# Will this change to a Trainium2 kernel pass its check?

The kernel runs 3 model parts in a row (siglip, confl, internlm) on the 8 cores of one Trainium2 chip. It is written with Tile and Bass and kept as a source tree under src/, which a build step joins into one file. The check builds it, runs it in the instruction-level simulator with the race detector on, and compares the outputs with a reference. The source before the change passes.

## The change

~~~diff
--- a/src/common/exchange.py
+++ b/src/common/exchange.py
@@ -10,7 +10,4 @@
     nc.gpsimd.remote_sem_update_broadcast(s.hello, s.sent, release=[])
 def sent(nc, s):
     nc.gpsimd.wait_ge(s.sent, 16 * s.sends)
-def window(nc, s):
-    sent(nc, s)
-    nc.gpsimd.nop().then_inc(s.window, 1)
 
--- a/src/common/sems.py
+++ b/src/common/sems.py
@@ -3,7 +3,7 @@
 vec_in1 vec_in2 vec_in3 qk_pe qk_dve qk_act v_pe
 v_act v_dve res_pe h1_act h1_dve vec_in cst_dve vec_pe vec_dve rot_pe rot_dve
 rot_act tab_pe tab_dve norm_in row_in glu_pe glu_act glu_dve cv_pe cv_dve cv_tr
-cv_act sent window sent0 il_rms il_new il_pt norm_in2 y2_pe y2_act kt_pe kt_act il_pe il_dve il_act il_sq fold_dve il_fold
+cv_act sent sent0 il_rms il_new il_pt norm_in2 y2_pe y2_act kt_pe kt_act il_pe il_dve il_act il_sq fold_dve il_fold
 fold_pe fold_w fold_k hand_pe y_dve""".split()
 HALVES = ["own_pe", "own_dve", "own_act", "res_in"]
 REMOTE = ["gat0", "gat1", "sct00", "sct01", "sct10", "sct11", "conv", "yout0", "yout1", "yout2", "last", "free", "hello", "rms"]
--- a/src/prologue.py
+++ b/src/prologue.py
@@ -36,46 +36,45 @@
     splan.load_rows(nc, a, stream, ins)
     cplan.load_rows(nc, a, stream, ins)
 def bulk(nc, a, s, stream, ins, rows, pid):
-    window = lambda n: nc.sync.wait_ge(s.window, n)
+    wait = lambda sem, n: nc.sync.wait_ge(sem, ARRIVE * n)
     keys = lambda *r: iplan.keys(nc.sync, a, stream, ins, range(*r))
     values = lambda *r: iplan.values(nc.sync, a, stream, ins, range(*r))
-    nc.sync.wait_ge(s.gat[1], ARRIVE)
+    wait(s.gat[1], 1)
     splan.load_rest(nc, a, s, stream, ins)
     cplan.load_first(nc, a, stream, ins)
+    cplan.load(nc, a, stream, ins, cplan.WO)
+    cplan.load(nc, a, stream, ins, cplan.PW2)
     nc.sync.wait_ge(s.vec_pe, 4)
-    nc.sync.wait_ge(s.sct[1][1], ARRIVE)
+    wait(s.sct[1][1], 1)
     keys(0, 1)
-    window(1)
+    wait(s.gat[1], 2)
     cplan.norms(nc, a, s, rows)
-    window(2)
-    cplan.load(nc, a, stream, ins, cplan.WQ)
-    cplan.load(nc, a, stream, ins, cplan.WO)
+    wait(s.sct[0][1], 2)
     keys(1, 3)
     values(2, 3)
-    window(3)
+    wait(s.sct[1][1], 2)
+    cplan.load(nc, a, stream, ins, cplan.WQ)
     keys(3, 5)
-    values(3, 4)
-    window(4)
-    keys(5, 7)
-    cplan.load(nc, a, stream, ins, cplan.PW2)
-    values(4, 5)
-    window(5)
+    wait(s.sct[0][1], 3)
+    keys(5, 6)
+    wait(s.gat[1], 4)
     cplan.load_gated(nc, a, s, ins, pid)
     iplan.weights(nc.sync, a, stream, ins)
-    values(2)
-    values(5, 6)
-    window(6)
+    values(0, 2)
+    wait(s.sct[1][1], 4)
+    keys(6, 7)
+    wait(s.gat[1], 5)
+    cplan.load_last(nc.sync, a, stream, ins, cplan.F2UP)
+    values(3, 4)
+    wait(s.conv, 1)
     keys(7, 8)
-    window(7)
-    cplan.load_last(nc.sync, a, stream, ins, cplan.F2UP)
-    values(6, 7)
-    window(8)
+    wait(s.sct[1][1], 5)
     cplan.load_last(nc.sync, a, stream, ins, cplan.F2DOWN)
-    window(9)
+    wait(s.sct[1][1], 6)
+    values(4, 5)
+    wait(s.gat[1], 7)
     iplan.last(nc.sync, a, stream, ins)
-    window(10)
-    values(7, 8)
-    window(11)
+    values(5, 8)
 def columns(nc, a, s, vs, vt, vc):
     ps = a.f32(7, vs.w)
     nc.tensor.wait_ge(s.col_act, 1)
--- a/src/schedule.py
+++ b/src/schedule.py
@@ -20,7 +20,6 @@
 def blocks(nc, a, s, stream, vs, vc, full):
     S, C = (lambda n: a["vecS"][:, vs.col[n] :]), (lambda n: a["vecC"][:, vc.col[n] :])
     C1 = lambda n: C(n)[:, 0:1]
-    window = lambda: exchange.window(nc, s)
     key = lambda c: keys.chunk(nc, a, s, stream, c, (4, 7))
     got = lambda h, k, factor, seeded=False: chain.collect(nc, a, s, h, k, factor, seeded)
     take = lambda h: chain.handover(nc, a, s, h, 1, 288)
@@ -38,7 +37,6 @@
     schain.settle(nc, a, s, 1)
     own.launch(nc, a, s, 1, 0, 288)
     own.save(nc, a, s, 1, 0, 288)
-    window()
     warm(nc, a, 7, 4)
     up_bias = a["vecS"][:, vs.col["b_up"] : vs.col["b_up"] + 4], S("b_up_t")
     sff.up(nc, a, s, stream, 0, up_bias, {})
@@ -46,10 +44,8 @@
     tables.expand(nc, a, s, stream, a["taps"])
     cqkv.clear(nc, a, s)
     sff.down(nc, a, s, stream, 0, {})
-    window()
     sff.up(nc, a, s, stream, 1, up_bias, {3: lambda: take(0), 4: lambda: go(0, 1, 0)})
     sff.down(nc, a, s, stream, 1, {1: lambda: out(0, 1)})
-    window()
     table(nc, a, ACT.Silu, 1)
     tables.turn(nc, a, s)
     warm(nc, a, 3, 4)
@@ -57,7 +53,6 @@
     down1 = lambda h, hooks: ff.down(nc, a, s, stream, h, "f1", 10 + 4 * h, (24 + 4 * h, 20 + 4 * h, 4), cplan.F1DOWN, hooks)
     up1(0, {2: lambda: take(1), 3: lambda: go(1, 1, 0)})
     down1(0, {0: lambda: out(1, 1)})
-    window()
     nc.tensor.wait_ge(s.tab_dve, 3)
     key(0)
     nc.tensor.wait_ge(s.up_act, 14)
@@ -74,7 +69,6 @@
     warm(nc, a, 10, 0)
     cqkv.project(nc, a, s, stream, 0, 4, C1)
     out(1, 2)
-    window()
     cqkv.rotate(nc, a, s, 0)
     warm(nc, a, 4, 5)
     cqkv.project(nc, a, s, stream, 1, 4, C1)
@@ -83,7 +77,6 @@
     keep(1, 2)
     outputs.send(nc, s, s.yout0, *((full[0], a[f"y0_{h}"][:, :], h) for h in range(2)))
     attn.run(nc, a, s, stream, 8, 4, (32, 28, 4), 3)
-    window()
     table(nc, a, ACT.Sigmoid, 3)
     go(0, 3, 2)
     out(0, 3)
@@ -92,7 +85,6 @@
     got(1, 3, 1.0, True)
     go(1, 3, 2)
     out(1, 3)
-    window()
     keep(1, 3)
     for b in range(4):
         mlp.free(nc, s, b)
@@ -103,7 +95,6 @@
     table(nc, a, ACT.Silu, 4)
     nc.tensor.wait_ge(s.kt_act, 6)
     conv.taps(nc, a, s)
-    window()
     iqkv.angles(nc, a)
     for c in (3, 4):
         keys.chunk(nc, a, s, stream, c, (2, 3))
@@ -113,7 +104,6 @@
     conv.norm(nc, a, s, C1)
     for j, h in enumerate((1, 0)):
         conv.project(nc, a, s, stream, h, (40 + 4 * j, 32 + 2 * j, 8 + 2 * j), {})
-    window()
     nc.tensor.wait_ge(s.cv_dve, 4)
     for h in (1, 0):
         got(h, 4, 1.0, True)
@@ -122,7 +112,6 @@
         for c in (5, 6) if h else ():
             key(c)
         keep(h, 4)
-    window()
     warm(nc, a, 7, 2)
     up2 = lambda j, h, hooks: ff.up(nc, a, s, stream, h, "f2", 18 + 4 * j, 6, C("b_f2up"), cplan.F2UP, hooks)
     down2 = lambda j, h, hooks, later=None: ff.down(nc, a, s, stream, h, "f2", 18 + 4 * j, (48 + 4 * j, 36 + 4 * j, 12), cplan.F2DOWN, hooks, later)
@@ -130,7 +119,6 @@
         iqkv.fold(nc, a, s, stream, C(f"ilm_g{t}"), t)
     up2(0, 1, {})
     down2(0, 1, {})
-    window()
     own.seed(nc, a, s, 1, 5, 256)
     up2(1, 0, {2: lambda: got(1, 5, 0.5, True)})
     def last_norm():
~~~

## Review

The diff removes the window semaphore and makes the sync-engine loads in bulk of src/prologue.py wait on arrival semaphores gat, sct and conv. What does the present source of src/prologue.py set up around bulk, and which loads appear there?

~~~text
$ cat -n src/prologue.py | sed -n '1,80p'
1	from src.common import consts, exchange, vectors
2	from src.common.exchange import ARRIVE
3	from src.confl import plan as cplan
4	from src.internlm import plan as iplan
5	from src.siglip import entry, qkv
6	from src.siglip import plan as splan
7	def first(nc, a, s, stream, ins, vs, vc, vt, rows):
8	    pid = nc.scalar.partition_id()
9	    entry.load(nc, a, s, ins, pid)
10	    splan.vectors(vs, ins)
11	    vectors.load(nc.sync, vs, a["rowS"], s.vec_in, slice(splan.FIRST))
12	    splan.load(nc, a, stream, ins)
13	    consts.make(nc, a, s)
14	    exchange.prepare(nc, s)
15	    cplan.norm_rows(nc, s, ins, rows)
16	    cplan.vectors(vc, vt, ins)
17	    iplan.vectors(vc, vt, ins)
18	    cplan.vectors_pid(vc, ins, pid)
19	    vectors.load(nc.sync, vs, a["rowS"], s.vec_in1, slice(splan.FIRST, None))
20	    vectors.load(nc.sync, vt, a["rowT"], s.vec_in3)
21	    vectors.load(nc.sync, vc, a["rowC"], s.vec_in2, slice(-cplan.PIDS))
22	    vectors.load(nc.scalar, vc, a["rowC"], s.vec_in2, slice(-cplan.PIDS, None))
23	    here = nc.sync.partition_id()
24	    nc.tensor.wait_ge(s.con_dve, 1)
25	    return here
26	def first_columns(nc, a, s, vs):
27	    ps = a.f32(7, vs.w)
28	    vectors.columns(nc, a, vs, a["rowS"], ps, (s.vec_in, 16 * splan.FIRST), s.vec_pe, slice(0, 18))
29	    nc.scalar.wait_ge(s.vec_pe, 1)
30	    nc.scalar.copy(a["biasA"][:, :], ps[:, 0:9])
31	    nc.scalar.copy(a["gainA"][:, :], ps[:, 9:18]).then_inc(s.col_act, 1)
32	def small(nc, a, s, stream, ins):
33	    for eng in (nc.scalar, nc.gpsimd):
34	        eng.wait_ge(s.gat[1], ARRIVE)
35	    splan.load_norm(nc, a, s, ins)
36	    splan.load_rows(nc, a, stream, ins)
37	    cplan.load_rows(nc, a, stream, ins)
38	def bulk(nc, a, s, stream, ins, rows, pid):
39	    window = lambda n: nc.sync.wait_ge(s.window, n)
40	    keys = lambda *r: iplan.keys(nc.sync, a, stream, ins, range(*r))
41	    values = lambda *r: iplan.values(nc.sync, a, stream, ins, range(*r))
42	    nc.sync.wait_ge(s.gat[1], ARRIVE)
43	    splan.load_rest(nc, a, s, stream, ins)
44	    cplan.load_first(nc, a, stream, ins)
45	    nc.sync.wait_ge(s.vec_pe, 4)
46	    nc.sync.wait_ge(s.sct[1][1], ARRIVE)
47	    keys(0, 1)
48	    window(1)
49	    cplan.norms(nc, a, s, rows)
50	    window(2)
51	    cplan.load(nc, a, stream, ins, cplan.WQ)
52	    cplan.load(nc, a, stream, ins, cplan.WO)
53	    keys(1, 3)
54	    values(2, 3)
55	    window(3)
56	    keys(3, 5)
57	    values(3, 4)
58	    window(4)
59	    keys(5, 7)
60	    cplan.load(nc, a, stream, ins, cplan.PW2)
61	    values(4, 5)
62	    window(5)
63	    cplan.load_gated(nc, a, s, ins, pid)
64	    iplan.weights(nc.sync, a, stream, ins)
65	    values(2)
66	    values(5, 6)
67	    window(6)
68	    keys(7, 8)
69	    window(7)
70	    cplan.load_last(nc.sync, a, stream, ins, cplan.F2UP)
71	    values(6, 7)
72	    window(8)
73	    cplan.load_last(nc.sync, a, stream, ins, cplan.F2DOWN)
74	    window(9)
75	    iplan.last(nc.sync, a, stream, ins)
76	    window(10)
77	    values(7, 8)
78	    window(11)
79	def columns(nc, a, s, vs, vt, vc):
80	    ps = a.f32(7, vs.w)
~~~

bulk is lines 38 to 78: lines 42 and 46 use ARRIVE, whose value those lines do not give, and windows 1 to 10 gate most loads, with window(11) last and no load of bulk behind it. What do src/common/exchange.py's functions increment and wait on, and what is ARRIVE?

~~~text
$ cat -n src/common/exchange.py | sed -n '1,60p'
1	ARRIVE = 16
2	def gather(nc, s, out, src, sem):
3	    s.sends += 1
4	    return nc.gpsimd.remote_dma_broadcast_einops(out, src, remote_sem=sem, local_sem=s.sent, repeat="R p f -> S p R f")
5	def scatter(nc, s, out, src, sem):
6	    s.sends += 1
7	    return nc.gpsimd.remote_dma_broadcast_einops(out, src, remote_sem=sem, local_sem=s.sent, rearrange="R (S i) u f -> S (R i) u f")
8	def prepare(nc, s):
9	    s.sends += 1
10	    nc.gpsimd.remote_sem_update_broadcast(s.hello, s.sent, release=[])
11	def sent(nc, s):
12	    nc.gpsimd.wait_ge(s.sent, 16 * s.sends)
13	def window(nc, s):
14	    sent(nc, s)
15	    nc.gpsimd.nop().then_inc(s.window, 1)
~~~

ARRIVE is 16; the window wait is a gpsimd wait for the sent count followed by an increment. How does src/schedule.py order the rounds, the stream readers and the window increments?

~~~text
$ cat -n src/schedule.py | sed -n '1,80p'
1	from concourse import mybir
2	from src import prologue
3	from src.common import exchange, mlp, outputs, own, plan, vectors
4	from src.common.arena import Arena
5	from src.common.exchange import ARRIVE
6	from src.common.sems import Sems
7	from src.common.stream import Stream
8	from src.common.warm import table, warm
9	from src.confl import attn, chain, conv, ff, tables
10	from src.confl import plan as cplan
11	from src.confl import qkv as cqkv
12	from src.internlm import keys, mix, scores, spread
13	from src.internlm import qkv as iqkv
14	from src.siglip import attn as sattn
15	from src.siglip import chain as schain
16	from src.siglip import ff as sff
17	from src.siglip import start
18	ACT = mybir.ActivationFunctionType
19	BF = mybir.dt.bfloat16
20	def blocks(nc, a, s, stream, vs, vc, full):
21	    S, C = (lambda n: a["vecS"][:, vs.col[n] :]), (lambda n: a["vecC"][:, vc.col[n] :])
22	    C1 = lambda n: C(n)[:, 0:1]
23	    window = lambda: exchange.window(nc, s)
24	    key = lambda c: keys.chunk(nc, a, s, stream, c, (4, 7))
25	    got = lambda h, k, factor, seeded=False: chain.collect(nc, a, s, h, k, factor, seeded)
26	    take = lambda h: chain.handover(nc, a, s, h, 1, 288)
27	    go = lambda h, k, n: chain.settle(nc, a, s, h, k, n)
28	    out = lambda h, k: own.launch(nc, a, s, h, k, 256)
29	    keep = lambda h, k: own.save(nc, a, s, h, k, 256)
30	    sattn.run(nc, a, s, stream)
31	    table(nc, a, ACT.Gelu_apprx_tanh, 0)
32	    warm(nc, a, 5, 4)
33	    schain.settle(nc, a, s, 0)
34	    own.launch(nc, a, s, 0, 0, 288)
35	    own.save(nc, a, s, 0, 0, 288)
36	    schain.collect(nc, a, s, 1)
37	    warm(nc, a, 4, 4)
38	    schain.settle(nc, a, s, 1)
39	    own.launch(nc, a, s, 1, 0, 288)
40	    own.save(nc, a, s, 1, 0, 288)
41	    window()
42	    warm(nc, a, 7, 4)
43	    up_bias = a["vecS"][:, vs.col["b_up"] : vs.col["b_up"] + 4], S("b_up_t")
44	    sff.up(nc, a, s, stream, 0, up_bias, {})
45	    tables.loaded(nc, s, stream)
46	    tables.expand(nc, a, s, stream, a["taps"])
47	    cqkv.clear(nc, a, s)
48	    sff.down(nc, a, s, stream, 0, {})
49	    window()
50	    sff.up(nc, a, s, stream, 1, up_bias, {3: lambda: take(0), 4: lambda: go(0, 1, 0)})
51	    sff.down(nc, a, s, stream, 1, {1: lambda: out(0, 1)})
52	    window()
53	    table(nc, a, ACT.Silu, 1)
54	    tables.turn(nc, a, s)
55	    warm(nc, a, 3, 4)
56	    up1 = lambda h, hooks: ff.up(nc, a, s, stream, h, "f1", 10 + 4 * h, 3, C("b_f1up"), cplan.F1UP, hooks)
57	    down1 = lambda h, hooks: ff.down(nc, a, s, stream, h, "f1", 10 + 4 * h, (24 + 4 * h, 20 + 4 * h, 4), cplan.F1DOWN, hooks)
58	    up1(0, {2: lambda: take(1), 3: lambda: go(1, 1, 0)})
59	    down1(0, {0: lambda: out(1, 1)})
60	    window()
61	    nc.tensor.wait_ge(s.tab_dve, 3)
62	    key(0)
63	    nc.tensor.wait_ge(s.up_act, 14)
64	    warm(nc, a, 9, 0)
65	    up1(1, {2: lambda: got(0, 2, 0.5), 3: lambda: go(0, 2, 1)})
66	    down1(1, {})
67	    nc.gpsimd.wait_ge(s.sct[1][1], ARRIVE * 3)
68	    out(0, 2)
69	    own.seed(nc, a, s, 1, 2, 256)
70	    key(1)
71	    got(1, 2, 0.5, True)
72	    go(1, 2, 1)
73	    nc.tensor.wait_ge(s.kt_act, 4)
74	    warm(nc, a, 10, 0)
75	    cqkv.project(nc, a, s, stream, 0, 4, C1)
76	    out(1, 2)
77	    window()
78	    cqkv.rotate(nc, a, s, 0)
79	    warm(nc, a, 4, 5)
80	    cqkv.project(nc, a, s, stream, 1, 4, C1)
~~~

What does the rest of src/schedule.py do after the rotate step, and where do its remaining window increments stand among the rounds?

~~~text
$ cat -n src/schedule.py | sed -n '81,160p'
81	    table(nc, a, ACT.Exp, 2)
82	    cqkv.rotate(nc, a, s, 1)
83	    keep(1, 2)
84	    outputs.send(nc, s, s.yout0, *((full[0], a[f"y0_{h}"][:, :], h) for h in range(2)))
85	    attn.run(nc, a, s, stream, 8, 4, (32, 28, 4), 3)
86	    window()
87	    table(nc, a, ACT.Sigmoid, 3)
88	    go(0, 3, 2)
89	    out(0, 3)
90	    key(2)
91	    keep(0, 3)
92	    got(1, 3, 1.0, True)
93	    go(1, 3, 2)
94	    out(1, 3)
95	    window()
96	    keep(1, 3)
97	    for b in range(4):
98	        mlp.free(nc, s, b)
99	    warm(nc, a, 5, 2)
100	    conv.glu(nc, a, s, stream, 0, 5, C1)
101	    warm(nc, a, 4, 2)
102	    conv.glu(nc, a, s, stream, 1, 5, C1)
103	    table(nc, a, ACT.Silu, 4)
104	    nc.tensor.wait_ge(s.kt_act, 6)
105	    conv.taps(nc, a, s)
106	    window()
107	    iqkv.angles(nc, a)
108	    for c in (3, 4):
109	        keys.chunk(nc, a, s, stream, c, (2, 3))
110	    for h in range(2):
111	        own.seed(nc, a, s, h, 4, 256)
112	    nc.tensor.wait_ge(s.kt_act, 10)
113	    conv.norm(nc, a, s, C1)
114	    for j, h in enumerate((1, 0)):
115	        conv.project(nc, a, s, stream, h, (40 + 4 * j, 32 + 2 * j, 8 + 2 * j), {})
116	    window()
117	    nc.tensor.wait_ge(s.cv_dve, 4)
118	    for h in (1, 0):
119	        got(h, 4, 1.0, True)
120	        go(h, 4, 3)
121	        out(h, 4)
122	        for c in (5, 6) if h else ():
123	            key(c)
124	        keep(h, 4)
125	    window()
126	    warm(nc, a, 7, 2)
127	    up2 = lambda j, h, hooks: ff.up(nc, a, s, stream, h, "f2", 18 + 4 * j, 6, C("b_f2up"), cplan.F2UP, hooks)
128	    down2 = lambda j, h, hooks, later=None: ff.down(nc, a, s, stream, h, "f2", 18 + 4 * j, (48 + 4 * j, 36 + 4 * j, 12), cplan.F2DOWN, hooks, later)
129	    for t in range(2):
130	        iqkv.fold(nc, a, s, stream, C(f"ilm_g{t}"), t)
131	    up2(0, 1, {})
132	    down2(0, 1, {})
133	    window()
134	    own.seed(nc, a, s, 1, 5, 256)
135	    up2(1, 0, {2: lambda: got(1, 5, 0.5, True)})
136	    def last_norm():
137	        own.average(nc, a, s, 1, 5)
138	        chain.final(nc, a, s, 1, 5)
139	        spread.turn(nc, a, s)
140	    def last_factor():
141	        spread.average(nc, a, s)
142	        spread.factor(nc, a, s)
143	    rest = []
144	    last_norm()
145	    down2(1, 0, {2: last_factor}, rest)
146	    spread.launch(nc, a, s)
147	    key(7)
148	    mix.residual(nc, a, s)
149	    nc.gpsimd.wait_ge(s.gat[1], ARRIVE * 7)
150	    for send in rest:
151	        send()
152	    mix.scatter(nc, a, s)
153	    warm(nc, a, 9, 0)
154	def tail(nc, a, s, full):
155	    outputs.send(nc, s, s.yout1, (full[2], a["y1_1"][:, :], 0))
156	    table(nc, a, ACT.Exp, 5)
157	    iqkv.project(nc, a, s, 7)
158	    iqkv.rotate(nc, a, s)
159	    scores.cached(nc, a, s, lambda: (own.seed(nc, a, s, 0, 5, 256), own.total(nc, a, s, 0, 5, 256)))
160	    scores.softmax(nc, a, s, lambda: own.add(nc, a, s, 0, 5, 256, 0.5))
~~~

Some of the loads in bulk go through cplan, imported from src/confl/plan.py. Into which tiles do load, load_first, load_gated, load_last and norms write, and on which engine and semaphore?

~~~text
$ cat -n src/confl/plan.py | sed -n '1,80p'
1	from concourse import bass
2	from src.confl.config import TAPS
3	(F1UP, F1DOWN, WQ, WK, WV, WO, COS, SIN, B_F1, B_O, PW2, B_PW2, B_F2, F2UP, F2DOWN) = range(20, 35)
4	PIDS = 2
5	ROW = {"b_f1down": (B_F1, 4), "b_o": (B_O, 5), "b_pw2": (B_PW2, 6), "b_f2down": (B_F2, 7)}
6	NORM = ("f1", "a", "c", "f2", "out")
7	def vectors(vec, row, ins):
8	    g = lambda n: ins[f"confl_{n}"]
9	    for n in ("b_f1up", "b_f2up"):
10	        vec.add(n, g(n), 4)
11	    for n in ("b_q", "b_k", "b_v", "g_dw", "b_dw"):
12	        vec.add(n, g(n))
13	    row.add("taps", g("taps").rearrange("j c -> (j c)"), 1, TAPS)
14	def vectors_pid(vec, ins, pid):
15	    for i, n in enumerate(("b_u", "b_gate")):
16	        vec.add(n, ins["confl_b_pw1"][bass.ds(pid * 128 + 1024 * i, 128)])
17	def rows(w, k):
18	    return w.rearrange("(p c) n -> p c n", c=k)
19	def load_first(nc, a, stream, ins):
20	    for i, n, k in ((F1UP, "f1up", 8), (F1DOWN, "f1down", 4)):
21	        stream.load(nc.sync, i, a[f"cw_{n}"][:, :, :], rows(ins[f"confl_w_{n}"], k))
22	def load(nc, a, stream, ins, which):
23	    g = lambda n: ins[f"confl_{n}"]
24	    put = lambda i, out, in_: stream.load(nc.sync, i, out, in_)
25	    if which == WQ:
26	        for i, n in enumerate("qkv"):
27	            put(WQ + i, a["cw_qkv"][:, i, :, :], rows(g(f"w_{n}"), 8))
28	    else:
29	        name = {WO: "o", PW2: "pw2"}[which]
30	        put(which, a[f"cw_{name}"][:, :, :], rows(g(f"w_{name}"), 1))
31	def load_rows(nc, a, stream, ins):
32	    for n, (i, k) in ROW.items():
33	        stream.load(nc.scalar, i, a["brow"][:, k, 0:256], ins[f"confl_{n}"].rearrange("(g w) -> g w", g=4))
34	    for i, n in enumerate(("cos", "sin")):
35	        stream.load(nc.scalar, COS + i, a["cs"][:, i, :, :], ins[f"confl_{n}"].rearrange("(p t) e -> p t e", t=4))
36	def load_gated(nc, a, s, ins, pid):
37	    for i in range(2):
38	        src = rows(ins["confl_w_pw1"], 8)[:, :, bass.ds(pid * 128 + 1024 * i, 128)]
39	        nc.sync.dma_start(out=a["cw_pw1"][:, i, :, :], in_=src).then_inc(s.pw_in, 16)
40	def norm_rows(nc, s, ins, rows):
41	    for i, n in enumerate(NORM):
42	        for j in range(2):
43	            nc.gpsimd.dma_start(out=rows[2 * i + j, :], in_=ins["confl_" + ("g_", "b_")[j] + n]).then_inc(s.row_in, 16)
44	def norms(nc, a, s, rows):
45	    nc.sync.wait_ge(s.row_in, 160)
46	    for g in range(4):
47	        src = rows[:, 256 * g : 256 * g + 256].unsqueeze(0).broadcast_to([32, 10, 256])
48	        nc.sync.dma_start(out=a["normL"][32 * g : 32 * g + 32, :, :], in_=src).then_inc(s.norm_in2, 16)
49	def load_last(eng, a, stream, ins, which):
50	    name, k = ("f2up", 8) if which == F2UP else ("f2down", 4)
51	    stream.load(eng, which, a[f"cw_{name}"][:, :, :], rows(ins[f"confl_w_{name}"], k))
~~~

The loads in bulk also go through iplan, imported from src/internlm/plan.py. Into which tiles do keys, values, weights and last write?

~~~text
$ cat -n src/internlm/plan.py | sed -n '1,80p'
1	KEY = range(40, 48)
2	VAL = range(50, 58)
3	W = range(60, 66)
4	WO = 66
5	KB, KQ, VB = 16, 8, 32
6	def vectors(vec, row, ins):
7	    for t in range(2):
8	        vec.add(f"ilm_g{t}", ins["internlm_g_a"][1024 * t : 1024 * t + 1024], 8)
9	    for n in ("cos", "sin"):
10	        row.add(n, ins[f"internlm_{n}"][0, :], starts=(0, 64))
11	def keys(eng, a, stream, ins, chunks):
12	    src = ins["internlm_k_past"].rearrange("(c b) k (q r) e -> c (b k q) (r e)", b=KB, q=KQ)
13	    for c in chunks:
14	        stream.load(eng, KEY[c], a["kTc"][:, KB * c : KB * c + KB, :].rearrange("p b e -> p (b e)"), src[c, :, :])
15	def values(eng, a, stream, ins, chunks):
16	    for c in chunks:
17	        src = ins["internlm_v_past"][KB * c : KB * c + KB].rearrange("(n z) k (p x) e -> z p (n k) (x e)", z=2, x=2)
18	        part, lo = divmod(KB * c, VB)
19	        for z in range(2):
20	            out = a[f"v{part}"][64 * z : 64 * z + 64, lo // 2 : lo // 2 + KB // 2, :, :].rearrange("p n x e -> p n (x e)")
21	            stream.load(eng, VAL[c] + 100 * (1 - z), out, src[z])
22	def weights(eng, a, stream, ins):
23	    for i, n in enumerate("qkv"):
24	        for t in range(2):
25	            src = ins[f"internlm_w_{n}"][1024 * t : 1024 * t + 1024, :].rearrange("(p c) n -> p c n", c=8)
26	            stream.load(eng, W[2 * i + t], a[f"iw_{n}"][:, 8 * t : 8 * t + 8, :], src)
27	def last(eng, a, stream, ins):
28	    stream.load(eng, WO, a["iw_o"][:, :, :], ins["internlm_w_o"].rearrange("(k p) n -> p k n", p=128))
~~~

The plan files name the destinations kTc, v0 to v3, the cw_ and the iw_ tiles. Which tiles share bytes with them in src/common/plan.py?

~~~text
$ cat -n src/common/plan.py | sed -n '1,80p'
1	from concourse import mybir
2	BF, F = mybir.dt.bfloat16, mybir.dt.float32
3	SLAB = 208896
4	def chain(o, end, *items):
5	    out = {}
6	    for name, dtype, *shape in items:
7	        n = 4 if dtype == F else 2
8	        for s in shape[1:]:
9	            n *= s
10	        out[name] = (o, shape, dtype)
11	        o += -(-n // 32) * 32
12	    assert o <= end, (items[0][0], o, end)
13	    return out
14	def constants():
15	    yield chain(0, 2176, ("ident", BF, 128, 128), ("sel", BF, 128, 2, 32), ("gsum", F, 128, 128), ("selg", BF, 4, 128),
16	                ("perm", BF, 128, 128), ("fold", F, 128, 32), ("ident32", F, 128, 128), ("junk", F, 128, 8), ("ones", F, 128, 1), ("parity", F, 128, 2))
17	    yield chain(208352, 208896, ("ones1", F, 1, 128), ("eps", F, 1, 2, 2))
18	    yield chain(2176, 11072, ("biasA", BF, 128, 9), ("gainA", F, 128, 9), ("vecS", F, 128, 64),
19	                ("vecC", F, 128, 64), ("taps", F, 128, 17), ("brow", BF, 4, 8, 288), ("qkvb", F, 128, 6))
20	def owner():
21	    both = lambda name, dtype, n: ((name + "0", dtype, 128, n), (name + "1", dtype, 128, n))
22	    yield chain(11072, 22528, ("xown", F, 128, 2, 288), *both("xn", BF, 288), *both("tmp", F, 288),
23	                *both("hsend", BF, 288), ("st", F, 128, 2, 6), ("mv", F, 128, 2, 2), ("tot", F, 128, 2, 4), ("nw", F, 128, 2, 8),
24	                *both("y0_", BF, 288), *both("y1_", BF, 256), ("y2", BF, 128, 256),
25	                ("selh", BF, 128, 2, 32), ("selgh", BF, 4, 128))
26	def exchange():
27	    both = lambda name, *shape: ((name + "0", BF, *shape), (name + "1", BF, *shape))
28	    yield chain(22528, 55296, *both("hall", 128, 8, 288), *both("part", 128, 2, 1152), *both("recv", 128, 2, 1152), *both("hid", 128, 5, 256))
29	    yield chain(50176, 55296, ("y2all", BF, 128, 8, 256))
30	    yield chain(31744, 40960, ("h1", BF, 128, 9, 512))
31	    yield chain(50176, 55296, ("x64", BF, 64, 1152))
32	def scratch():
33	    yield chain(55296, 67776, ("qT", BF, 128, 2, 512), ("kT", BF, 128, 2, 512), ("V", BF, 128, 4, 144), ("P", BF, 128, 3, 512),
34	                ("PT", BF, 128, 2, 512), ("mixT", BF, 128, 2, 512), ("sm", F, 128, 4, 4))
35	    yield chain(55296, 67776, ("rowS", BF, 1, 5632))
36	    yield chain(67776, 86272, ("cs", BF, 128, 2, 4, 32), ("cexp", BF, 128, 8, 128), ("cosT", BF, 128, 512), ("sinT", BF, 128, 512),
37	                ("swap", BF, 128, 128), ("diag", BF, 128, 15, 128), ("uT", BF, 128, 526), ("qraw", BF, 128, 512), ("kraw", BF, 128, 512),
38	                ("vraw", BF, 128, 2, 256), ("rt", F, 128, 2, 256), ("sig", F, 128, 2, 256), ("cst", F, 128, 4, 6), ("cmv", F, 128, 4, 2),
39	                ("csq", F, 128, 2, 4), ("ctot", F, 128, 2, 4), ("cstall", F, 128, 8, 8), ("cn", BF, 128, 4, 128))
40	    yield chain(68288, 70336, ("inverse", BF, 128, 3, 128))
41	    yield chain(67776, 86272, ("it1", F, 128, 256), ("it2", F, 128, 128), ("rot", F, 128, 128), ("prod", F, 128, 256), ("vT", BF, 128, 128),
42	                ("vN", BF, 128, 128), ("qI", BF, 128, 128, 2), ("sT", F, 128, 256), ("im", F, 128, 6), ("isum", F, 128, 10),
43	                ("iP", F, 128, 2, 129), ("iPz", BF, 128, 2, 2, 2, 64), ("idiag", BF, 128, 2, 128), ("iPT", BF, 128, 2, 64, 2, 2), ("mixI", BF, 128, 2, 128), ("y2o", BF, 128, 256),
44	                ("rms1", F, 128, 1), ("rms", F, 128, 1), ("rscale", F, 128, 1))
45	def weights():
46	    yield chain(86272, 94464, ("normS", BF, 128, 2, 288), ("normL", BF, 128, 10, 256))
47	    yield chain(94880, 128480, ("sw_qkv", BF, 128, 3, 9, 144), ("sw_o", BF, 128, 2, 1152), ("sw_up", BF, 128, 9, 538), ("sw_down", BF, 128, 5, 1152))
48	    yield chain(94464, 102656, ("v0", BF, 128, 16, 2, 128))
49	    yield chain(102656, 110848, ("v1", BF, 128, 16, 2, 128))
50	    yield chain(112096, 128480, ("v2", BF, 128, 16, 2, 128), ("v3", BF, 128, 16, 2, 128))
51	    yield chain(128480, 175584, ("cw_f1up", BF, 128, 8, 512), ("cw_f1down", BF, 128, 4, 1024), ("cw_qkv", BF, 128, 3, 8, 128), ("cw_o", BF, 128, 1, 1024),
52	                ("cw_pw1", BF, 128, 2, 8, 128), ("cw_pw2", BF, 128, 1, 1024), ("cw_f2up", BF, 128, 8, 512), ("cw_f2down", BF, 128, 4, 1024))
53	    yield chain(128480, 144864, ("iw_q", BF, 128, 16, 256), ("iw_k", BF, 128, 16, 128), ("iw_v", BF, 128, 16, 128))
54	    yield chain(144864, 153056, ("iw_o", BF, 128, 16, 256))
55	    yield chain(175584, SLAB, ("kTc", BF, 128, 128, 128))
56	    yield chain(191968, 208352, ("rowT", BF, 1, 2048), ("sg_qkv", BF, 128, 3, 9, 144))
57	    yield chain(175584, 191968, ("rowC", BF, 1, 4096))
58	def tables():
59	    for part in (constants, owner, exchange, scratch, weights):
60	        yield from part()
~~~

Lines 48 to 55 of src/common/plan.py place iw_q, iw_k, iw_v and iw_o from 128480 on, in the same span as the cw_ tiles, and place v0, v1, v2, v3 and kTc at 94464 to 128480 and from 175584. src/schedule.py shows rounds launched through own. Which counts of round k does src/common/own.py wait for, on which engine, and where is the gather?

~~~text
$ cat -n src/common/own.py | sed -n '1,80p'
1	from concourse import mybir
2	from src.common import exchange
3	from src.common.exchange import ARRIVE
4	from src.common.rsqrt import rsqrt1
5	ALU = mybir.AluOpType
6	BANK = 5
7	BIAS = (0, 1, 4, 5, 6, 7)
8	DIRECT = ((0, 3, 4), (0, 2, 3, 4, 5))
9	HALVED = (2, 5)
10	def place(a, h, k, W):
11	    return a.f32(BANK + h, W) if k in DIRECT[h] else a["xown"][:, h, 0:W]
12	def ones(a, h, k):
13	    return (a["selh"], a["selgh"]) if k in DIRECT[h] and k in HALVED else (a["sel"], a["selg"])
14	def stat(a, h):
15	    return a.bank[BANK + h][:, 500:502]
16	def epsilon(nc, a, h, k, first):
17	    return nc.tensor.matmul(stat(a, h), a["ones1"][:, :], a["eps"][:, int(k > 0), :], start=first, stop=False, skip_group_check=True)
18	def seed(nc, a, s, h, k, W):
19	    t, ps, direct = nc.tensor, a.f32(BANK + h, W), k in DIRECT[h]
20	    t.wait_ge(s.own_dve[h], 2 * k + 2)
21	    t.wait_ge(s.own_act[h], sum(j < k for j in DIRECT[h]))
22	    if direct:
23	        t.matmul(ps, a["ident32"][:, :], a["xown"][:, h, 0:W], start=True, stop=False, skip_group_check=True)
24	    epsilon(nc, a, h, k, not direct)
25	    t.matmul(ps, ones(a, h, k)[1][:, :], a["brow"][:, BIAS[k], 0:W], start=False, stop=False, skip_group_check=True)
26	def total(nc, a, s, h, k, W):
27	    t, ps, recv, sel = nc.tensor, a.f32(BANK + h, W), a[f"recv{h}"], ones(a, h, k)[0]
28	    for u in range(2):
29	        t.wait_ge(s.sct[h][u], ARRIVE * (k + 1))
30	        for g in range(4):
31	            i = t.matmul(ps[32 * g : 32 * g + 32, :], sel[:, u, :], recv[:, u, g * W : g * W + W], start=False, stop=u == 1, skip_group_check=True)
32	    i.then_inc(s.own_pe[h], 1)
33	def add(nc, a, s, h, k, W, factor):
34	    v, x = nc.vector, a["xown"][:, h, 0:W]
35	    v.drain()
36	    v.wait_ge(s.own_pe[h], 2 * k + 2)
37	    if k not in DIRECT[h]:
38	        v.scalar_tensor_tensor(x, a.f32(BANK + h, W), factor, x, ALU.mult, ALU.add)
39	        v.drain()
40	def update(nc, a, s, h, k, W, factor=1.0):
41	    add(nc, a, s, h, k, W, factor)
42	    rows(nc, a, s, h, place(a, h, k, W))
43	def rows(nc, a, s, h, x):
44	    v, st, mv = nc.vector, a["st"][:, h, :], a["mv"][:, h, :]
45	    v.bn_stats(st, x)
46	    v.drain()
47	    v.bn_aggr(mv, st)
48	    v.drain()
49	    v.scalar_tensor_tensor(mv[:, 1:2], mv[:, 0:1], mv[:, 0:1], mv[:, 1:2], ALU.mult, ALU.add).then_inc(s.own_dve[h], 1)
50	def average(nc, a, s, h, k):
51	    nc.tensor.wait_ge(s.own_dve[h], 2 * k + 3)
52	    nc.tensor.matmul(stat(a, h), a["gsum"][:, :], a["mv"][:, h, :], start=False, stop=True, skip_group_check=True).then_inc(s.own_pe[h], 1)
53	def moments(nc, a, s, h, k):
54	    v, ps, tot = nc.vector, stat(a, h), a["tot"][:, h, :]
55	    v.wait_ge(s.own_pe[h], 2 * k + 3)
56	    v.tensor_scalar(tot[:, 2:3], ps[:, 0:1], ps[:, 0:1], ps[:, 1:2], ALU.mult, ALU.subtract)
57	    return ps[:, 0:1], rsqrt1(v, tot[:, 2:3], a["nw"][:, h, :])
58	def normalize(nc, a, s, h, k, W, gain, bias):
59	    v, xn, tmp = nc.vector, a[f"xn{h}"][:, 0:W], a[f"tmp{h}"][:, 0:W]
60	    mean, r = moments(nc, a, s, h, k)
61	    v.scalar_tensor_tensor(tmp, place(a, h, k, W), mean, gain, ALU.subtract, ALU.mult)
62	    v.drain()
63	    v.scalar_tensor_tensor(xn, tmp, r, bias, ALU.mult, ALU.add)
64	    turn(nc, a, s, h, W)
65	def turn(nc, a, s, h, W):
66	    v, xn, K = nc.vector, a[f"xn{h}"][:, 0:W], W // 32
67	    v.drain()
68	    v.transpose(a[f"hsend{h}"][:, 0:W].rearrange("p (c t) -> p c t", c=K), xn.rearrange("p (q c) -> p c q", c=K)).then_inc(s.own_dve[h], 1)
69	def save(nc, a, s, h, k, W):
70	    nc.scalar.wait_ge(s.own_dve[h], 2 * k + 4)
71	    nc.scalar.copy(a["xown"][:, h, 0:W], place(a, h, k, W)).then_inc(s.own_act[h], 1)
72	def launch(nc, a, s, h, k, W, hold=True):
73	    nc.gpsimd.wait_ge(s.own_dve[h], 2 * k + 4)
74	    exchange.gather(nc, s, a[f"hall{h}"][:, :, 0:W], a[f"hsend{h}"][:, 0:W], s.gat[h])
75	    if hold:
76	        exchange.sent(nc, s)
~~~

The sct counts are in src/common/own.py line 29 and the gather in line 74. In which order do steps, down and the hooks of src/common/mlp.py read the weights and send?

~~~text
$ cat -n src/common/mlp.py | sed -n '1,80p'
1	from concourse import mybir
2	from src.common import exchange, tokens
3	from src.common.exchange import ARRIVE
4	ACT = mybir.ActivationFunctionType
5	def up(nc, a, s, h, n, K, w, sizes, func, bias, arrived, loaded, hooks):
6	    t, hall, hid = nc.tensor, a[f"hall{h}"], a[f"hid{h}"]
7	    t.wait_ge(s.gat[h], ARRIVE * arrived)
8	    t.wait_ge(*loaded)
9	    for m, rows in enumerate(sizes):
10	        ps = a.f32((n + m) % 2, 256)
11	        free(nc, s, (n + m) % 2)
12	        if n + m > 1:
13	            t.wait_ge(s.up_act, n + m - 1)
14	        for c in range(K):
15	            i = t.matmul(ps[0:rows, :], w(c, m), tokens.half(hall, c), start=c == 0, stop=c == K - 1)
16	        i.then_inc(s.up_pe, 1)
17	        nc.scalar.wait_ge(s.up_pe, n + m + 1)
18	        nc.scalar.activation(hid[0:rows, m, :], ps[0:rows, :], func, bias=bias(m)[0:rows, 0:1]).then_inc(s.up_act, 1)
19	        hooks.get(m, lambda: None)()
20	def pieces(D):
21	    return [(u, lo, min(512, D - lo)) for u in range(2) for lo in range(0, D, 512)]
22	def free(nc, s, bank):
23	    if bank in s.pieces:
24	        nc.tensor.wait_ge(*s.pieces.pop(bank))
25	def steps(nc, a, s, h, n, D, lhs, sizes, w, ready, loaded, dve=(), later=None, banks=(2, 3)):
26	    t, part, count = nc.tensor, a[f"part{h}"], len(pieces(D)) // 2
27	    def copied(q):
28	        mine = sum(p in dve for p in range(q))
29	        return n[1] + q - mine, n[2] + mine
30	    def step(q, u, lo, cols):
31	        if q == 0:
32	            t.wait_ge(*loaded)
33	        bank = banks[(n[0] + q) % len(banks)]
34	        free(nc, s, bank)
35	        ps, on_dve = a.f32(bank, cols), q in dve
36	        s.pieces[bank] = (s.dn_dve, copied(q + 1)[1]) if on_dve else (s.dn_act, copied(q + 1)[0])
37	        for m, rows in enumerate(sizes):
38	            if q == 0 or (u == 1 and lo == 0):
39	                t.wait_ge(*ready[m] if q == 0 else ready[-1])
40	            i = t.matmul(ps, lhs(m, u), w[0:rows, m, lo : lo + cols], start=m == 0, stop=m == len(sizes) - 1)
41	        i.then_inc(s.dn_pe, 1)
42	        eng = nc.vector if on_dve else nc.scalar
43	        eng.wait_ge(s.dn_pe, n[0] + q + 1)
44	        out = part[:, u, lo : lo + cols]
45	        (eng.tensor_copy(out, ps) if on_dve else eng.copy(out, ps)).then_inc(s.dn_dve if on_dve else s.dn_act, 1)
46	        if q % count == count - 1:
47	            send = lambda: scatter(nc, a, s, h, u, D, copied(q + 1))
48	            send() if later is None else later.append(send)
49	    return [lambda q=q, p=p: step(q, *p) for q, p in enumerate(pieces(D))]
50	def down(todo, hooks):
51	    for q, step in enumerate(todo):
52	        step()
53	        hooks.get(q, lambda: None)()
54	def scatter(nc, a, s, h, u, D, copies):
55	    nc.gpsimd.wait_ge(s.dn_act, copies[0])
56	    nc.gpsimd.wait_ge(s.dn_dve, copies[1])
57	    exchange.scatter(nc, s, a[f"recv{h}"][:, u : u + 1, 0:D], a[f"part{h}"][:, u : u + 1, 0:D], s.sct[h][u])
~~~

The scatter on sct[h][u] is in src/common/mlp.py line 57 and the gat wait in line 7. Hazards: kTc, v and iw loads over sg_qkv, sw_ or cw_ bytes; part or hsend rewritten before gpsimd's sent wait, which window also gave; counts; a sync queue that starves a reader. src/schedule.py calls tables.loaded inside the first MLP. Which stream keys does src/confl/tables.py wait for, and could they sit behind a new wait?

~~~text
$ cat -n src/confl/tables.py | sed -n '1,50p'
1	from concourse import mybir
2	from src.confl import plan
3	from src.confl.config import TAPS
4	ALU = mybir.AluOpType
5	def expand(nc, a, s, stream, taps):
6	    v, cs, ident = nc.vector, a["cs"], a["ident"]
7	    for i in range(2):
8	        v.wait_ge(*stream.at(plan.COS + i))
9	        for t in range(4):
10	            e = a["cexp"][:, 4 * i + t, :].rearrange("p (h z e) -> p h z e", h=2, z=2)
11	            src = cs[:, i, t, :].unsqueeze(1).broadcast_to([128, 2, 32])
12	            v.tensor_scalar(e[:, :, 0, :], src, -1.0 if i else 1.0, None, ALU.mult)
13	            x = v.tensor_copy(e[:, :, 1, :], src)
14	    x.then_inc(s.tab_dve, 1)
15	    sw = a["swap"][:, :].rearrange("p (b z e) -> p b z e", b=2, z=2)
16	    idv = ident[:, :].rearrange("p (b z e) -> p b z e", b=2, z=2)
17	    for z in range(2):
18	        v.tensor_copy(sw[:, :, z, :], idv[:, :, 1 - z, :])
19	    for j in range(TAPS):
20	        v.tensor_scalar(a["diag"][:, j, :], ident[:, :], taps[:, j : j + 1], None, ALU.mult)
21	    v.memset(a["uT"][:, :], 0.0).then_inc(s.tab_dve, 1)
22	def turn(nc, a, s):
23	    t, v = nc.tensor, nc.vector
24	    t.wait_ge(s.tab_dve, 1)
25	    for n in range(8):
26	        x = t.transpose(a.b16(7)[:, n * 128 : n * 128 + 128], a["cexp"][:, n, :], a["ident"][:, :])
27	    x.then_inc(s.tab_pe, 1)
28	    v.wait_ge(s.tab_pe, 1)
29	    for i, dst in enumerate((a["cosT"], a["sinT"])):
30	        x = v.tensor_copy(dst[:, :].rearrange("e (p t) -> e t p", t=4), a.b16(7)[:, 512 * i : 512 * i + 512].rearrange("e (t p) -> e t p", t=4))
31	    x.then_inc(s.tab_dve, 1)
32	def loaded(nc, s, stream):
33	    for i, _ in plan.ROW.values():
34	        nc.tensor.wait_ge(*stream.at(i))
35	    nc.vector.wait_ge(s.norm_in2, 64)
~~~

src/confl/tables.py waits on streams in line 34 and norm_in2 in line 35, inside the first MLP. Which lines of src/siglip read sw_qkv, sw_o, sw_up, sw_down or sg_qkv, and which load or wait for them?

~~~text
$ grep -rnE 's[wg]_|stream\.|launch|scatter|ready|sct|gat\[' src/siglip
src/siglip/ff.py:7:    cols = a["sw_up"][:, :, 0:512].rearrange("p c (q m) -> p c m q", m=4)
src/siglip/ff.py:8:    w = lambda c, m: cols[:, c, m, :] if m < 4 else a["sw_up"][:, c, 512:538]
src/siglip/ff.py:9:    mlp.up(nc, a, s, h, 5 * h, K, w, FF, ACT.Gelu_apprx_tanh, lambda m: bias[0][:, m : m + 1] if m < 4 else bias[1][:, 0:1], 2, stream.at(plan.UP), hooks)
src/siglip/ff.py:12:    ready = [(s.up_act, 5 * h + m + 1) for m in range(5)]
src/siglip/ff.py:13:    nc.tensor.wait_ge(*stream.at(plan.DOWN_T))
src/siglip/ff.py:14:    mlp.down(mlp.steps(nc, a, s, h, (12 + 6 * h, 8 + 6 * h, 4), D, lhs, FF, a["sw_down"], ready, stream.at(plan.DOWN)), hooks)
src/siglip/chain.py:6:        nc.tensor.wait_ge(*stream.at(load))
src/siglip/start.py:12:        own.launch(nc, a, s, h, -1, W, h == 0)
src/siglip/attn.py:30:    ready = [(s.at_x, 2 * h + 1), (s.at_x, 2 * h + 2)]
src/siglip/attn.py:31:    return mlp.steps(nc, a, s, h, (6 * h, 4 * h, 2 * h), D, lhs, [128, 128], a["sw_o"], ready, stream.at(plan.WO), (1, 4), banks=(2, 3, 0, 1))
src/siglip/plan.py:18:        stream.load(nc.scalar, WQ + i, a["sw_qkv"][:, i, :, :], rows(g(n), 9))
src/siglip/plan.py:21:        stream.load(nc.scalar, i, a["brow"][:, i - BO, :], ins[f"siglip_{n}"].rearrange("(g w) -> g w", g=4))
src/siglip/plan.py:27:    put = lambda i, out, in_: stream.load(nc.sync, i, out, in_)
src/siglip/plan.py:29:    put(WO, a["sw_o"][0:DH, :, :], g("w_o").rearrange("(h p) n -> p h n", p=DH))
src/siglip/plan.py:30:    put(UP, a["sw_up"][:, :, :], rows(g("w_up"), 9))
src/siglip/plan.py:31:    put(DOWN, a["sw_down"][:, 0:4, :], rows(g("w_down")[0:512, :], 4))
src/siglip/plan.py:32:    put(DOWN_T, a["sw_down"][0:26, 4, :], g("w_down")[512:538, :])
src/siglip/qkv.py:11:    for n in ("sw_o", "qT", "kT", "mixT"):
src/siglip/qkv.py:13:        n in ("sw_o", "mixT") and x.then_inc(s.zero, 1)
src/siglip/qkv.py:16:    t, w, ps, bias = nc.tensor, a["sw_qkv"], a.f32(FOLD, 6), a["biasA"]
src/siglip/qkv.py:18:    t.wait_ge(*stream.at(plan.WQ + part))
src/siglip/qkv.py:26:    nc.vector.wait_ge(*stream.at(plan.WQ + i))
src/siglip/qkv.py:28:    nc.vector.tensor_tensor(a["sg_qkv"][:, i, :, :], a["sw_qkv"][:, i, :, :], gain, ALU.mult).then_inc(s.fold_w, 1)
src/siglip/qkv.py:31:    nc.scalar.wait_ge(*stream.at(plan.WK))
src/siglip/qkv.py:33:        x = nc.scalar.activation(a["sg_qkv"][:, 1, c, :], a["sw_qkv"][:, 1, c, :], ACT.Copy, scale=a["gainA"][:, c : c + 1])
src/siglip/qkv.py:39:    t, hall, w = nc.tensor, a[f"hall{h}"], a["sg_qkv"]
src/siglip/qkv.py:40:    t.wait_ge(s.gat[h], ARRIVE)
src/siglip/qkv.py:71:    eng.wait_ge(s.gat[h], ARRIVE)
src/siglip/qkv.py:74:    t, h1, w, ps = nc.tensor, a["h1"], a["sg_qkv"], a.f32(V[u % 2], QKV)
~~~

siglip reads sg_qkv and the sw_ tiles on tensor, vector and scalar. In src/siglip/attn.py, where do the first scatters of part0 and part1 stand in the order on gpsimd, with no sent wait between a scatter and launch(0, 0)?

~~~text
$ cat -n src/siglip/attn.py | sed -n '1,75p'
1	from src.common import attention, mlp
2	from src.siglip import chain, plan, qkv
3	from src.siglip.config import D, DH
4	def run(nc, a, s, stream):
5	    q = lambda hd, t: a["qT"][:, hd, t * 128 : t * 128 + 128]
6	    k = lambda hd: a["kT"][:, hd, :]
7	    v = lambda c, hd: a["V"][:, c, hd * DH : hd * DH + DH]
8	    mix = lambda hd, h: a["mixT"][0:DH, hd, h * 256 : h * 256 + 256]
9	    for sem in (s.qk_dve, s.qk_act):
10	        nc.tensor.wait_ge(sem, 2)
11	    def fill():
12	        qkv.keys(nc, a, s, 1, (0, 1))
13	        qkv.keep_q(nc, a, s, 1)
14	    def values():
15	        nc.tensor.wait_ge(s.qk_dve, 4)
16	        for u in range(2):
17	            qkv.values(nc, a, s, u)
18	    def rest():
19	        for u in range(2, 4):
20	            qkv.values(nc, a, s, u)
21	        nc.tensor.wait_ge(s.v_act, 2)
22	        nc.tensor.wait_ge(s.v_dve, 2)
23	    half0 = project(nc, a, s, stream, 0)
24	    attention.run(nc, a, s, 0, q, k, v, mix, lambda hd: a["qkvb"][0:DH, 4 + hd : 5 + hd], DH, 0, fill, {0: [values], 1: [rest], 8: half0[0:3], 9: half0[3:6]})
25	    mlp.down(project(nc, a, s, stream, 1), {})
26	    chain.loaded(nc, s, stream)
27	    chain.collect(nc, a, s, 0)
28	def project(nc, a, s, stream, h):
29	    lhs = lambda m, u: a["mixT"][:, m, h * 256 + u * 128 : h * 256 + u * 128 + 128]
30	    ready = [(s.at_x, 2 * h + 1), (s.at_x, 2 * h + 2)]
31	    return mlp.steps(nc, a, s, h, (6 * h, 4 * h, 2 * h), D, lhs, [128, 128], a["sw_o"], ready, stream.at(plan.WO), (1, 4), banks=(2, 3, 0, 1))
~~~

src/siglip/attn.py lines 24 to 27 send both halves before launch(0, 0), with no sent wait there. Does the changed kernel pass?

## Verdict

1. The change drops window and its gpsimd sent waits; bulk's sync loads wait on gat, sct and conv instead.
2. Bytes: v0 to v3 reuse the sw_ tiles. values(2, 3) waits for sct01 32, after tensor's sw_o work; the other values wait for gat1 64 or later. keys(5, 6) and keys(6, 7) reuse sg_qkv after sct01 48 and sct11 64. iw_q, iw_k, iw_v overwrite cw_f1 after gat1 64, a gather behind down1(1); iw_o follows gat1 112. WO, PW2, F2UP, F2DOWN take bytes not reused before.
3. Counts: own.total waits on tensor for sct[h][u] at ARRIVE * (k + 1), the form of bulk's sct counts, and the launch of round k comes behind that wait.
4. Blocking: vector's norm_in2 wait needs gat1 32, launched at schedule line 39. key(6) needs sct11 64, sent in attn.run; F2DOWN needs sct11 80, sent in conv.project. No cycle was found.
5. Weightiest risk: part1 of round 4 is rewritten in down2(0, 1) with no sent wait between its scatter and gather (1, 4). Round 0 likewise has no sent wait between scatter and gather (0, 0) before part0 is rewritten. The detector's exact rule was not read, so this stays open, likely harmless.

Forecast: passes.

## The check

~~~text
tile_stack_siglip_confl_internlm.py: 41 modules, 1604 lines
Relative error of output 0 in the simulator: 3.650e-03
Relative error of output 1 in the simulator: 4.978e-03
Relative error of output 2 in the simulator: 6.309e-03
1 passed
~~~

## What the pass rests on

The check gave 1 passed, with relative errors 3.650e-03, 4.978e-03 and 6.309e-03, and does not show why. src/common/plan.py lines 51 and 53 start iw_q and cw_f1up at 128480. Without sync's wait for gat[1] count 4, does the write of iw_q meet up1(1)'s reads?

The wait for gat[1] count 4 in bulk keeps iplan.weights from writing iw_q, iw_k and iw_v over cw_f1up and cw_f1down. That gather is launched behind the round 2 total of half 1, which needs the scatters of down1(1). Without it, the last arrival ahead on sync is sct[0][1] count 48, which follows down1(0) alone; up1(1) and down1(1) on tensor are then unordered with the loads. The kernel should fail with a data race between the iw_q load and tensor's reads of cw_f1up.

~~~diff
--- a/src/prologue.py
+++ b/src/prologue.py
@@ -57,7 +57,6 @@
     keys(3, 5)
     wait(s.sct[0][1], 3)
     keys(5, 6)
-    wait(s.gat[1], 4)
     cplan.load_gated(nc, a, s, ins, pid)
     iplan.weights(nc.sync, a, stream, ins)
     values(0, 2)
~~~

Data race likely: RaceCondition in the simulator, on the iw_q load from the sync engine against tensor's matmul reads of cw_f1up in up1(1); likely on several workers, before any output is compared.

~~~text
tile_stack_siglip_confl_internlm.py: 41 modules, 1603 lines
E   concourse.bass_interp.WorkerRaceCondition: Worker process crashed during simulation: 1 (exit code 1), 2 (exit code 1), 3 (exit code 1), 4 (exit code 1), 5 (exit code 1), 6 (exit code 1), 7 (exit code 1), 8 (exit code 1)
E   Worker 1 raised bass_rust.RaceCondition: Single-core race (core 0)
E   WRITE(timed_kernel/iw_q_206) without proper synchronization with prior op READ(timed_kernel/cw_f1up_198) which is PE instruction #663, but this WRITE is only synchronized with PE instructions through #637. The current op is SDMA packets on HWDGE queue of SP (qSPDynamicHW) engines 0,1,2,3,4,5,6,7,8,9,10,11,12,13,14,15 (#44 on engine 0).
E   Prior Instruction I-1753 :  PE Matmult wait:S[up_act]>=13 out=[dt.float32@bank0_set:[[512, 128], [1, 256]]] in=[dt.bfloat16@timed_kernel/hall1_132_set:[[2304, 128], [16, 2], [288, 8], [1, 16]], dt.bfloat16@timed_kernel/cw_f1up_198_set:[[4096, 128], [4, 128]]] start_tensor_calc=True stop_tensor_calc=False tile_size=(128, 128) tile_position=(0, 0)  layer=timed_kernel
E   Current Instruction I-677 :  SP DMACopy wait:S[load14]>=16 out=[dt.bfloat16@timed_kernel/iw_q_206_set:[[4096, 128], [1, 2048]]] in=[dt.bfloat16@internlm_w_q_set:[[2048, 128], [1, 2048]]] queue=qSPDynamicHW mode=Copy oob_is_err=True cce_op=AluOpType.bypass single_packet=False ant_dge_precooked=True  update:S[load14]+=16 layer=timed_kernel
E   Prior READ AP: PhysicalAccessPattern(ap=[[4096, 128], [4, 128]], offset=0, dtype=dt.bfloat16, dynamic_ap_info=None, memref='timed_kernel/cw_f1up_198', memsetref='timed_kernel/cw_f1up_198_set', shape_register=None, bass_ap=None)
E   Current WRITE AP: PhysicalAccessPattern(ap=[[4096, 128], [1, 2048]], offset=0, dtype=dt.bfloat16, dynamic_ap_info=None, memref='timed_kernel/iw_q_206', memsetref='timed_kernel/iw_q_206_set', shape_register=None, bass_ap=None)
E   Shadow view of prior READ:999
E   Shadow view of current WRITE:1145
E   Prior Instruction Traceback:
E     File "test_sim_stack_siglip_confl_internlm.py", line 1161, in test_tile_stack_siglip_confl_internlm
E       _rtest()
E     File "test_sim_stack_siglip_confl_internlm.py", line 867, in test_tile_stack_siglip_confl_internlm
E       _ret = tile_stack_siglip_confl_internlm_kernel(tc, ins, outs)
E     File "src/main.py:6, in tile_stack_siglip_confl_internlm_kernel
E       schedule__run(tc, ins, outs)
E     File "src/schedule.py:168, in schedule__run
E       schedule__blocks(nc, a, s, stream, vs, vc, full)
E     File "src/schedule.py:60, in schedule__blocks
E       up1(1, {2: lambda: got(0, 2, 0.5), 3: lambda: go(0, 2, 1)})
E     File "src/schedule.py:52, in <lambda>
E       up1 = lambda h, hooks: confl_ff__up(nc, a, s, stream, h, "f1", 10 + 4 * h, 3, C("b_f1up"), confl_plan__F1UP, hooks)
E     File "src/confl/ff.py:7, in confl_ff__up
E       common_mlp__up(nc, a, s, h, n, confl_config__K, lambda c, m: cols[:, c, m, :], confl_config__FF, confl_ff__ACT.Silu, lambda m: bias[:, m : m + 1], arrived, stream.at(load), hooks)
E     File "src/common/mlp.py:15, in common_mlp__up
E       i = t.matmul(ps[0:rows, :], w(c, m), common_tokens__half(hall, c), start=c == 0, stop=c == K - 1)
E   Current Instruction Traceback:
E     File "test_sim_stack_siglip_confl_internlm.py", line 1161, in test_tile_stack_siglip_confl_internlm
E       _rtest()
E     File "test_sim_stack_siglip_confl_internlm.py", line 867, in test_tile_stack_siglip_confl_internlm
E       _ret = tile_stack_siglip_confl_internlm_kernel(tc, ins, outs)
E     File "src/main.py:6, in tile_stack_siglip_confl_internlm_kernel
E       schedule__run(tc, ins, outs)
E     File "src/schedule.py:167, in schedule__run
E       prologue__bulk(nc, a, s, stream, ins, norms[:, :], pid)
E     File "src/prologue.py:61, in prologue__bulk
E       internlm_plan__weights(nc.sync, a, stream, ins)
E     File "src/internlm/plan.py:26, in internlm_plan__weights
E       stream.load(eng, internlm_plan__W[2 * i + t], a[f"iw_{n}"][:, 8 * t : 8 * t + 8, :], src)
E     File "src/common/stream.py:13, in load
E       eng.dma_start(out=out, in_=in_).then_inc(self.ring[i % common_stream__RING], 16)
E   caused by RuntimeError: in instruction I-677: OpDebugInfo(OpDebugInfoData { op_name: None, tensorizer_id: None, filename: Some("tile_stack_siglip_confl_internlm.py"), lineno: Some(78), bass_funcname: Some("common_stream__Stream.load"), kernel_name: Some("test_tile_stack_siglip_confl_internlm:timed_kernel"), 
E   (The other workers' errors are in this exception's `raised`, and on stderr.)
1 failed
~~~

## Why

In src/common/plan.py, cw_f1up and iw_q both start at 128480. In the changed src/prologue.py, sync waits for gat[1] at 64 before iplan.weights. That count needs out(1, 2), which src/schedule.py calls after got(1, 2), where tensor waits for the round 2 scatters of down1(1). The changed kernel passed. With that wait alone removed, RaceCondition named the iw_q write against tensor's read of cw_f1up in up1(1), PE instruction #663, with the write synchronized with PE only through #637. The runs do not isolate the other replaced waits, nor the rewriting of part1 after the dropped sent waits. The iw_q load held where sync first waited for a signal following the launch of out(1, 2), window 5 or gat[1] at 64, and raced where sct[0][1] at 48 was the last arrival awaited.

Read before the verdict: src/prologue.py:1-80, src/common/exchange.py:1-60, src/schedule.py:1-80, src/schedule.py:81-160, src/confl/plan.py:1-80, src/internlm/plan.py:1-80, src/common/plan.py:1-80, src/common/own.py:1-80, src/common/mlp.py:1-80, src/confl/tables.py:1-50, src/siglip/attn.py:1-75.
